# Will this change to a Trainium2 kernel pass its check?

The kernel runs 3 model parts in a row (pythia1b, helium, granmoe) on the 8 cores of one Trainium2 chip. It is written with Tile and Bass and kept as a source tree under src/, which a build step joins into one file. The check builds it, runs it in the instruction-level simulator with the race detector on, and compares the outputs with a reference. The source before the change passes.

## The change

~~~diff
--- a/src/granmoe/body.py
+++ b/src/granmoe/body.py
@@ -32,6 +32,6 @@
     finish.residual(k, 6)
 def late_rows(k):
     p_finish.open_late(k, (5, 0))
-    warm_wide(k, 6, 7, k.a["w_down"][:, 0, :512])
+    warm_wide(k, 6, 3, k.a["w_down"][:, 0, :512])
     k.pieces_late = p_finish.rows_late(k, (5, 0))
 
--- a/src/schedule.py
+++ b/src/schedule.py
@@ -48,6 +48,8 @@
         section.finish(f"bank{bank.number}", *bank.free)
     section.finish("x w_v w_q w_k h_a h_m w_up", k.up_done)
     section.finish("w_gate h_up_lo h_up_hi h_in0 h_in1 recv_b0 recv_b1", k.gate_up_done)
+    section.finish("rows_8 rows_1 row_trig trig_raw rope_tab rope_tmp junk q_t k_t v_r probs probs_t", k.gate_up_done)
+    section.finish("g_wq g_wk g_wv f_tmp send_b h_sq recv_early own_early fold_tmp", k.gate_up_done)
     section.finish("k_past", k.keys_read)
     section.finish("hid_a", k.hid_ready[0, 7])
     section.finish("mix_t", k.mixed)
@@ -113,6 +115,7 @@
     early = exchange.Job("rows_early", [row_transfer(k.a["piece_early"], k.a["rows_early"])], (k.piece_early, arrival(k, "gated")))
     exchange.to_root(k, [early])
 def end_of_layer_two(k):
+    k.pe.wait_ge(k.counts["pe"].sem, 9999)
     take(h_body.down_lane(k, 0))
     h_body.send_lane(k, 0)
 def layer_three(k):
~~~

## Review

The change adds a wait of 9999 on a pe semaphore in end_of_layer_two, releases more tiles at gate_up_done in schedule.py, and changes a warm_wide run. How does schedule.py order sections, and where does end_of_layer_two, where the new wait stands, come in that order?

~~~text
$ cat -n src/schedule.py | sed -n '1,80p'
1	from src.common import consts, exchange, store, vectors
2	from src.common.exchange import arrival, row_transfer, sent
3	from src.common.kit import take
4	from src.common.shapes import OWN
5	from src.granmoe import body as g_body
6	from src.granmoe import finish as g_finish
7	from src.granmoe import load as g_load
8	from src.granmoe import prepare
9	from src.granmoe import project
10	from src.helium import body as h_body
11	from src.helium import load as h_load
12	from src.pythia1b import load, norm, prompt, second
13	def run(k):
14	    with k.open("constants", ends=("pool",)):
15	        consts.emit(k)
16	        norm.constants(k)
17	        prepare.constants(k)
18	    with k.open("first") as section:
19	        layer_one(k)
20	        layer_two(k)
21	        finish_first(k, section)
22	        store.rows_landed(k, section, "rows_b")
23	    store.prompt_b(k)
24	    with k.open("second") as section:
25	        forget_first(k)
26	        end_of_layer_two(k)
27	        layer_three(k)
28	        store.rows_landed(k, section, "rows_early")
29	        section.finish("rows_h0", k.pieces_h[0])
30	        section.finish("rows_h1", k.pieces_h[1])
31	        section.finish("g_part recv_z", k.part_z)
32	        section.finish("g_rows", k.residual_kept)
33	        section.finish("rows_late", *k.pieces_late)
34	    store.prompt_early(k)
35	    stored(k, "rows_h0", store.helium_0)
36	    stored(k, "rows_h1", store.helium_1)
37	    stored(k, "rows_late", store.prompt_late)
38	    with k.open("final"):
39	        g_finish.fold(k, 1)
40	        exchange.all_sent(k)
41	    store.decoded(k)
42	def finish_first(k, section):
43	    section.finish("hid_b", k.keys_read)
44	    section.finish("h_hid h_root", k.joined[6])
45	    section.finish("w_o w_down recv_x", k.now("pe"))
46	    section.finish("h_down", k.now("pe"), *k.stream.marks("h_down"))
47	    for bank in k.banks[:4]:
48	        section.finish(f"bank{bank.number}", *bank.free)
49	    section.finish("x w_v w_q w_k h_a h_m w_up", k.up_done)
50	    section.finish("w_gate h_up_lo h_up_hi h_in0 h_in1 recv_b0 recv_b1", k.gate_up_done)
51	    section.finish("k_past", k.keys_read)
52	    section.finish("hid_a", k.hid_ready[0, 7])
53	    section.finish("mix_t", k.mixed)
54	    section.finish("own_b", k.folded_b)
55	    section.finish("f_q f_k f_v", k.weights_folded)
56	    section.finish("keys_t", k.keys_repeated)
57	    section.finish("recv_y0 recv_y1", k.h_in_ready[1, 7])
58	    section.finish("y_last", k.kept)
59	    section.finish("v_past v_stage0 v_stage1 v_stage2 v_stage3", k.values_made)
60	    section.finish("recv_z", k.parts_cleared)
61	    section.finish("g_x g_mix", k.cleared)
62	    section.finish("x_own", k.small["rest"].now())
63	    section.finish("rows_2", k.small["biases"].now())
64	    section.finish_loads("g_wo")
65	    section.finish("send_h", k.now("act"))
66	def forget_first(k):
67	    k.hid_ready, k.joined = {key: None for key in k.hid_ready}, [None] * 7
68	    k.mixed = k.folded_early = k.keys_repeated = k.cleared = k.kept = None
69	def stored(k, rows, out):
70	    with k.open(rows) as section:
71	        store.rows_landed(k, section, rows)
72	    out(k)
73	def layer_one(k):
74	    for sp_half, act_half in zip(load.prompt(k, 0), load.prompt(k, 1)):
75	        k.stream.load(k.sp, *sp_half)
76	        k.stream.load(k.act, *act_half)
77	    vectors.load_gains(k)
78	    vectors.load_small(k)
79	    k.stream.feed(load.projections(k) + load.up(k) + load.out(k))
80	    vectors.load_own(k)
~~~

The wait stands before down_lane in section second, and the releases sit in finish_first at section first's end; the part calling end_of_layer_two is run line 26. What are k.pe and k.counts in src/common/kit.py, and where does it take its sections from?

~~~text
$ cat -n src/common/kit.py | sed -n '1,39p'
1	from itertools import islice
2	from concourse import mybir
3	from src.common.order import ENGINES, Bank, Count, Section, hold
4	from src.common.stream import Stream
5	ALU = mybir.AluOpType
6	ACT = mybir.ActivationFunctionType
7	class Kit:
8	    def __init__(self, tc, arena, ins, outs):
9	        self.tc, self.nc, self.a, self.ins, self.outs = tc, tc.nc, arena, ins, outs
10	        self.pe, self.act, self.dve = tc.nc.tensor, tc.nc.scalar, tc.nc.vector
11	        self.pool, self.sp = tc.nc.gpsimd, tc.nc.sync
12	        self.counts = {name: Count(self, "count_" + name) for name in ENGINES}
13	        self.banks = [Bank(b) for b in range(8)]
14	        self.section, self.seen = None, {}
15	        self.stream = Stream(self)
16	        self.small = {name: Count(self, "small_" + name, step=16) for name in ("gains", "trig", "biases", "rest")}
17	        self.loaded, self.ports, self.squared = {}, {}, ()
18	    def all_counts(self):
19	        return [*self.counts.values(), *self.stream.slots, *self.small.values()]
20	    def open(self, name, ends=("pe", "act", "dve")):
21	        return Section(self, name, ends)
22	    def hold(self, engine, *marks):
23	        hold(self, engine, marks)
24	    def done(self, engine, inst):
25	        return self.counts[engine].mark(inst)
26	    def settle(self, engine, inst):
27	        mark = self.done(engine, inst)
28	        self.hold(getattr(self, engine), mark)
29	        return mark
30	    def now(self, engine):
31	        return self.counts[engine].now()
32	    def bank(self, number):
33	        self.hold(self.pe, *self.banks[number].free)
34	        self.banks[number].free = ()
35	    def release(self, number, *marks):
36	        self.banks[number].free += marks
37	def take(steps, n=99):
38	    for _ in islice(steps, n):
39	        pass
~~~

The wait uses k.counts["pe"].sem and the releases use a section object whose definition has not been seen. How does src/common/order.py define the counts, the increments and their waits?

~~~text
$ cat -n src/common/order.py | sed -n '1,77p'
1	from typing import NamedTuple
2	ENGINES = ("pe", "act", "dve", "pool", "sp")
3	class Mark(NamedTuple):
4	    sem: object
5	    value: int
6	    section: str | None
7	class Count:
8	    def __init__(self, k, name, step=1):
9	        self.k, self.sem, self.step, self.value = k, k.tc.alloc_semaphore(name), step, 0
10	    def mark(self, inst):
11	        inst.then_inc(self.sem, self.step)
12	        self.value += self.step
13	        return self.now()
14	    def now(self):
15	        return Mark(self.sem, self.value, self.k.section.name)
16	class Bank:
17	    def __init__(self, number):
18	        self.number, self.free = number, ()
19	class Past(dict):
20	    def __missing__(self, name):
21	        return None
22	class Section:
23	    def __init__(self, k, name, ends):
24	        self.k, self.name, self.ends, self.finished = k, name, ends, {}
25	    def finish(self, names, *marks):
26	        for name in names.split():
27	            self.finished[name] = marks
28	    def finish_loads(self, names):
29	        for name in names.split():
30	            self.finished[name] = self.k.stream.marks(name)
31	    def __enter__(self):
32	        k = self.k
33	        assert k.section is None
34	        k.section, k.seen = self, {}
35	        for count in k.all_counts():
36	            count.value = 0
37	        for bank in k.banks:
38	            bank.free = ()
39	        k.a.touched.clear()
40	        k.loaded = Past()
41	        self.done = {}
42	        k.tc.no_sync_barrier()
43	        self.critical = k.tc.tile_critical(name=self.name, done=self.done)
44	        self.critical.__enter__()
45	        return self
46	    def __exit__(self, kind, value, trace):
47	        k = self.k
48	        if kind is None:
49	            self.list_done()
50	        k.section = None
51	        stop = self.critical.__exit__(kind, value, trace)
52	        if kind is None:
53	            k.tc.no_sync_barrier()
54	        return stop
55	    def list_done(self):
56	        k = self.k
57	        ends = [k.counts[name].now() for name in self.ends if k.counts[name].value]
58	        lists = {(m.sem, m.value): [] for marks in self.finished.values() for m in marks}
59	        free = {f"bank{b.number}": b.free for b in k.banks}
60	        for name in sorted(k.a.touched):
61	            marks = self.finished.get(name) or free.get(name) or ends
62	            for mark in marks:
63	                assert mark.section == self.name, f"{name}: finished at a mark of section {mark.section}"
64	                lists.setdefault((mark.sem, mark.value), []).append(k.a.whole(name))
65	        for c in k.all_counts():
66	            if c.value:
67	                lists.setdefault((c.sem, c.value), [])
68	        self.done.update(lists)
69	def hold(k, engine, marks):
70	    for mark in marks:
71	        if mark is None:
72	            continue
73	        assert mark.section in (None, k.section.name), f"a mark of section {mark.section} is waited for in {k.section.name}"
74	        key = (id(engine), id(mark.sem))
75	        if k.seen.get(key, 0) < mark.value:
76	            engine.wait_ge(mark.sem, mark.value)
77	            k.seen[key] = mark.value
~~~

In order.py a mark holds a semaphore, a value and a section name; Count.mark adds an increment to an instruction, the counted value is set to 0 on entering a section, and hold emits wait_ge; the raw wait bypasses k.seen. list_done takes the marks given to finish for a touched tile ahead of the end marks, and enters the marks of each finish as keys of done= (order.py 58-68). Open hazards: an unreachable 9999 wait on pe, and tiles freed at gate_up_done while still read. Which docs lines speak of wait_ge or of a deadlock?

~~~text
$ grep -rnE 'wait_ge|deadlock|never be met|never reach|hang' docs
(library or docs, not printed)
~~~

schedule.py line 10 imports src/helium/body.py as h_body, whose down_lane follows the new wait. Which pe work precedes gate_up_done there, and what does down_lane call?

~~~text
$ cat -n src/helium/body.py | sed -n '1,51p'
1	from src.common import exchange
2	from src.common.exchange import arrival, sent
3	from src.common.fold import to_rows
4	from src.common.shapes import EARLY
5	from src.helium import down, gate_up, norm
6	from src.pythia1b import finish
7	DOWN_BANKS = (0, 1, 2, 3)
8	EARLY_BANK, ROOT_BANK = 1, 7
9	LAST_BANK = 7
10	def squares(k, lane):
11	    norm.squares(k, lane, sent(k, "part_b0"), sent(k, "part_b1"))
12	def inputs(k):
13	    k.h_in_ready = {}
14	    for lane in range(2):
15	        norm.scale_input(k, lane)
16	    norm.add_squares(k)
17	def gate_and_up(k):
18	    k.joined, k.gated = [None] * 7, [None] * 7
19	    k.act.preload_act_table_set("natural_log_exp_and_others")
20	    opened = finish.residual(k, "early", EARLY_BANK)
21	    filled = gate_up.together(k, (0, 1, 2))
22	    k.folded_early = finish.fold_early(k, EARLY_BANK, opened)
23	    norm.root(k, ROOT_BANK)
24	    k.act.preload_act_table_set("silu_and_others")
25	    gate_up.scale(k, 0, filled)
26	    gate_up.scale(k, 1, filled)
27	    for f in range(4):
28	        gate_up.join(k, f)
29	        gate_up.scale(k, f + 2, filled if f == 0 else gate_up.single(k, f + 2))
30	    early_rows(k)
31	    gate_up.join(k, 4)
32	    gate_up.join(k, 5)
33	    gate_up.scale(k, 6, gate_up.single(k, 6))
34	    gate_up.join(k, 6)
35	    k.gate_up_done = k.now("pe")
36	def early_rows(k):
37	    (k.piece_early,) = to_rows(k, k.a["own_early"], [(slice(0, EARLY), k.a["piece_early"])], EARLY_BANK, ("act",), k.folded_early)
38	def down_first(k):
39	    for d in range(3):
40	        down.product(k, d, DOWN_BANKS[d], range(6))
41	    for d in range(8):
42	        bank = LAST_BANK if d == 7 else DOWN_BANKS[d % 4]
43	        down.keep_part(k, d, bank, down.product(k, d, bank, range(6, 7) if d < 3 else range(7)), "act")
44	def down_lane(k, lane):
45	    for n, d in enumerate(range(8 + lane, 16, 2)):
46	        bank = DOWN_BANKS[n % 4]
47	        down.keep_part(k, d, bank, down.product(k, d, bank, range(7)), "dve" if n % 2 else "act")
48	        yield
49	def send_lane(k, lane):
50	    send = exchange.lane_of(k.a["send_h"], lane)
51	    exchange.scatter(k, f"part_h{lane}", send, k.a[f"recv_h{lane}"], k.now("act"), k.now("dve"), arrival(k, "gated"))
~~~

The body.py lines showed gate_up_done as k.now("pe"), taken behind the call of gate_up.join for index 6. The docs grep pointed to docs/SKILL.md line 168, which names the Tile page's Critical sections part. Which lines of that page state how tile_critical treats semaphores, values and done?

~~~text
$ grep -rnE tile_critical docs/trainium-docs/programming-models/02-tile.md
(library or docs, not printed)
~~~

The grep pointed to programming-models/02-tile.md lines 118 to 140 on raw Bass bodies and done=. What do lines 116 to 180 say of a section's waits, of done= and of a semaphore's value on entry?

~~~text
$ cat -n docs/trainium-docs/programming-models/02-tile.md | sed -n '116,180p'
(library or docs, not printed)
~~~

The Tile page's lines 116 to 180 say that, in a section with done=, a body's wait_ge with a constant value on a semaphore listed there is raised by what that semaphore had counted at entry; list_done (order.py 65-67) lists each count that was raised in the section. The tiles g_wq, g_wk, g_wv and f_tmp are released at gate_up_done by the change. Which engines in src/granmoe/prepare.py read and write them?

~~~text
$ cat -n src/granmoe/prepare.py | sed -n '1,74p'
1	from concourse import bass_isa
2	from src.common.consts import diagonal
3	from src.common.kit import ALU
4	from src.common.shapes import P
5	from src.granmoe.config import COLUMNS, HEAD, LANES, NEW, PAST, ROWS, SEQS, TILES
6	from src.granmoe.load import STAGES
7	from src.pythia1b.plan import GAIN_G
8	GROUP = 3
9	def constants(k):
10	    k.settle("pool", k.pool.memset(k.a["pick_biases"], 1.0))
11	    k.pool.memset(k.a["pick_biases"][0:1, :], 0.0)
12	    parity, pick = k.a["parity"], k.a["pick_new"]
13	    k.settle("pool", k.pool.memset(parity, 0.0))
14	    k.settle("pool", k.pool.memset(parity[0:64, :, 0, :], 1.0))
15	    k.settle("pool", k.pool.memset(parity[64:128, :, 1, :], 1.0))
16	    k.settle("pool", k.pool.memset(pick, 0.0))
17	    k.settle("pool", diagonal(k, pick, NEW, 1.0, step=0))
18	def transpose_keys(k, group, bank):
19	    k.bank(bank)
20	    k.hold(k.pe, k.loaded["k_past"])
21	    out = k.a.bf16(bank, P, GROUP, LANES, ROWS)
22	    for g in range(GROUP):
23	        for lane in range(LANES):
24	            for parity in range(2):
25	                b = 2 * (group * GROUP + g) + parity
26	                keys = k.a["k_past"][:, b, HEAD * lane : HEAD * (lane + 1)]
27	                half = out[HEAD * parity : HEAD * (parity + 1), g, lane, :]
28	                last = k.pe.transpose(half, keys, k.a["ident"][:ROWS, :ROWS])
29	    k.keys_read = k.done("pe", last)
30	    return k.keys_read
31	def keep_keys(k, group, bank, transposed, engine):
32	    on, copy = (k.dve, k.dve.tensor_copy) if engine == "dve" else (k.act, k.act.copy)
33	    k.hold(on, transposed)
34	    pairs = k.a["keys_t"][:, group * GROUP : (group + 1) * GROUP, :PAST]
35	    k.release(bank, k.done(engine, copy(pairs, k.a.bf16(bank, P, GROUP, PAST))))
36	def repeat_keys(k):
37	    k.hold(k.pool, *k.keys_made)
38	    k.keys_repeated = k.done("pool", k.pool.tensor_copy(k.a["keys_t"][:, :, PAST:], k.a["keys_t"][:, :, : COLUMNS - PAST]))
39	def load_library(k):
40	    k.settle("pool", k.pool.partition_all_reduce(k.a["row_sum"][:, 0, :], k.a["row_max"][:, 0, :], P, bass_isa.ReduceOp.max))
41	def clear_parts(k):
42	    k.hold(k.pool, k.gate_up_done)
43	    k.parts_cleared = k.settle("pool", k.pool.memset(k.a["recv_z"], 0.0))
44	def sort_values(k):
45	    k.hold(k.dve, k.gate_up_done)
46	    for n, seqs in enumerate(STAGES):
47	        k.hold(k.dve, k.loaded[f"v_stage{n}"])
48	        source = k.a[f"v_stage{n}"].rearrange("p b (l e) -> p l b e", l=LANES)
49	        sorted_ = k.a["v_past"].rearrange("p l (b e) -> p l b e", b=SEQS)[:, :, seqs, :]
50	        k.values_made = k.done("dve", k.dve.tensor_copy(sorted_, source))
51	def _turned(k, w, out):
52	    by_cos, by_sin = (k.a["f_tmp"][:, n, :].rearrange("p (d h e) -> p d h e", d=TILES, h=2) for n in range(2))
53	    k.hold(k.dve, k.now("dve"))
54	    for n, product in enumerate((by_cos, by_sin)):
55	        trig = k.a["g_trig"][:, n, :].unsqueeze(1).unsqueeze(1).broadcast_to([P, TILES, 2, 32])
56	        yield k.done("dve", k.dve.tensor_tensor(product, w.rearrange("p d (h e) -> p d h e", h=2), trig, ALU.mult))
57	    c, s = by_cos, by_sin
58	    k.hold(k.dve, k.now("dve"))
59	    yield k.done("dve", k.dve.tensor_tensor(c[:, :, 0, :], c[:, :, 0, :], s[:, :, 1, :], ALU.subtract))
60	    yield k.done("dve", k.dve.tensor_tensor(c[:, :, 1, :], c[:, :, 1, :], s[:, :, 0, :], ALU.add))
61	    k.hold(k.dve, k.now("dve"))
62	    yield from _gained(k, k.a["f_tmp"][:, 0, :].rearrange("p (d m) -> p d m", d=TILES), out)
63	def _gained(k, w, out):
64	    gain = k.a["gains"][:, GAIN_G : GAIN_G + TILES].unsqueeze(2).broadcast_to([P, TILES, HEAD])
65	    for copy in range(2):
66	        yield k.done("dve", k.dve.tensor_tensor(out[:, :, copy * HEAD : (copy + 1) * HEAD], w, gain, ALU.mult))
67	def fold_weights(k):
68	    k.hold(k.dve, k.biases_made, k.loaded["g_wq"])
69	    for g in range(2):
70	        yield from _turned(k, k.a["g_wq"][:, :, g * HEAD : (g + 1) * HEAD], k.a["f_q"][:, :, g, :])
71	    k.hold(k.dve, k.loaded["g_wk"])
72	    yield from _turned(k, k.a["g_wk"], k.a["f_k"])
73	    k.hold(k.dve, k.loaded["g_wv"])
74	    yield from _gained(k, k.a["g_wv"], k.a["f_v"])
~~~

f_tmp and g_wq are used by dve. The third part of the change is in late_rows, where warm_wide changes its bank from 7 to 3. Which banks does src/granmoe/body.py use around late_rows?

~~~text
$ cat -n src/granmoe/body.py | sed -n '1,36p'
1	from src.common.fold import to_rows
2	from src.common.kit import take
3	from src.common.shapes import OWN
4	from src.common.warm import warm_wide
5	from src.granmoe import attend, finish, project
6	from src.helium import body as h_body
7	from src.helium import finish as h_finish
8	from src.pythia1b import finish as p_finish
9	from src.pythia1b import second
10	FILL = 2
11	def decode(k, lane_1):
12	    k.act.preload_act_table_set("natural_log_exp_and_others")
13	    late, lane_0 = second.down_late(k, (0, 1, 2, 3)), h_finish.fold_on_dve(k, 0)
14	    squared = project.inputs(k, 6)
15	    take(lane_1)
16	    h_body.send_lane(k, 1)
17	    project.root(k, 4, squared)
18	    projected = project.products(k, 5)
19	    take(late, FILL)
20	    project.keep(k, 5, projected)
21	    scored = attend.scores(k, 4)
22	    powers = attend.powers(k, 4, attend.top(k, 4, scored))
23	    take(late)
24	    k.late_parts = k.now("act")
25	    take(lane_0)
26	    folded = h_finish.fold(k, 1, 0)
27	    attend.sums(k, (6, 5), powers)
28	    halves = [(slice(96 * n, 96 * n + 96), k.a[f"rows_h{n}"][:, :OWN]) for n in range(2)]
29	    k.pieces_h = to_rows(k, k.a["own_h"], halves, 2, ("act", "dve"), folded, k.folded_h)
30	    mixed = attend.mix(k, 1)
31	    k.part_z = attend.output(k, 4, mixed)
32	    finish.residual(k, 6)
33	def late_rows(k):
34	    p_finish.open_late(k, (5, 0))
35	    warm_wide(k, 6, 7, k.a["w_down"][:, 0, :512])
36	    k.pieces_late = p_finish.rows_late(k, (5, 0))
~~~

Line 4 of src/granmoe/body.py imports warm_wide from src/common/warm.py. Does it take the bank through k.bank, so that bank 3's readers are waited for?

~~~text
$ cat -n src/common/warm.py | sed -n '1,9p'
1	from src.common.shapes import P
2	def warm(k, count, bank=0):
3	    k.bank(bank)
4	    for _ in range(count):
5	        k.pe.matmul(k.a.f32(bank, P, P), k.a["ident"], k.a["ones"], start=True, stop=True)
6	def warm_wide(k, count, bank, moving):
7	    k.bank(bank)
8	    for _ in range(count):
9	        k.pe.matmul(k.a.f32(bank, P, 512), k.a["ident"], moving, start=True, stop=True)
~~~

warm_wide takes its bank with k.bank, which holds pe for the bank's free marks, so bank 3's readers are waited for. The lines of src/helium/body.py showed that down_lane uses down.product and keep_part. Which engines in src/helium/down.py wait for pe in the first steps after the new wait?

~~~text
$ cat -n src/helium/down.py | sed -n '1,23p'
1	from src.common.shapes import HALF, P
2	from src.helium.config import HID_TILES, tile_rows
3	FIRST = 168
4	def product(k, d, bank, hidden):
5	    i, j = divmod(d, 2)
6	    if hidden[0] == 0:
7	        k.bank(bank)
8	    out = k.a.f32(bank, P, HALF)
9	    for f in hidden:
10	        k.hold(k.pe, k.loaded[f"h_down{f}"], k.joined[f])
11	        rows = tile_rows(f)
12	        cols = k.a["h_down"][:rows, f, :].rearrange("p (i q j) -> p i j q", i=8, j=2)[:, i, j, :]
13	        last = k.pe.matmul(out, cols, k.a["h_hid"][:rows, f, :], start=f == 0, stop=f == HID_TILES - 1)
14	    return k.done("pe", last)
15	def keep_part(k, d, bank, filled, name):
16	    engine, copy = (k.dve, k.dve.tensor_copy) if name == "dve" else (k.act, k.act.copy)
17	    out = k.a.f32(bank, P, HALF)
18	    k.hold(engine, filled)
19	    if d < 8:
20	        k.shared = k.done(name, copy(k.a["send_x"][:, 24 * d : 24 * d + 24], out[:, FIRST:]))
21	    kept = k.done(name, copy(k.a["send_h"][:, d, :], out))
22	    k.release(bank, kept)
23	    return kept
~~~

keep_part holds act and dve for pe marks. Still open: the release of the other tiles at gate_up_done in its full detail. Does the raw wait of 9999 on pe stop the changed kernel?

## Verdict

1. The change adds a raw pe wait at 9999 on the pe count, at the start of end_of_layer_two, releases more tiles at gate_up_done, and moves warm_wide from bank 7 to bank 3.
2. Before, pe went straight to down_lane, and the kernel's own pe waits came from hold in order.py 69-77, with values taken from marks. The new wait bypasses hold.
3. kit.py 12 gives the pe count step 1, and kit.py 25 increments it at a mark. down.py 13-14 marks the pe matmul behind the wait. The Tile page says that, in a section with done=, a constant wait_ge of the body on a listed semaphore is raised by what it had counted at entry, and order.py 65-67 lists the pe count, so earlier increments do not meet it. The pe marks of this section stand behind the wait on the same engine.
4. keep_part (down.py 18) holds act and dve for these marks, so they likely stop too.
5. Bank 3: warm.py 7 calls k.bank, which holds pe for the bank's free marks (kit.py 33), so its readers are waited for.
6. Releases: list_done (order.py 61) swaps the end marks for gate_up_done. f_tmp and g_wq are used by dve (prepare.py 51-74); the wait that puts that dve work before gate_up_done was not read, so a data race there stays open.
7. The wait weighs most: deadlock. A value limit in the build is not excluded.

Forecast: deadlock.

## The check

~~~text
tile_stack_pythia1b_helium_granmoe.py: 42 modules, 1699 lines
E   concourse.bass_interp.DeadlockException: Deadlock detected!
Core 6 deadlocked waiting for Sem101 (count_pe), sem=105 is_ge 107 in I-6983
Core 6 deadlocked waiting for Sem101 (count_pe), sem=105 is_ge 10104 in I-6963
Core 6 deadlocked waiting for Sem101 (count_pe), sem=105 is_ge 106 in I-6973
Core 6 deadlocked waiting for Sem102 (count_act), sem=108 is_ge 110 in I-6995
Core 6 deadlocked waiting for Sem144 (arrived_rows_h0), sem=0 is_ge 80 in I-6492
(cores stuck: [0, 1, 2, 3, 4, 5, 6, 7]; every core's waits and its program are in check.log)
1 failed
~~~

## Finding the cause

The run answered that the wait stops the kernel: Core 6 stands in I-6963 at count_pe 105 against 10104. Which check.log lines show I-6963 and its neighbours, and so the source line of that wait?

~~~text
$ grep -rnE 'I-6963|Core [0-7] deadlocked.*10104' check.log
19: Core 6 deadlocked waiting for Sem101 (count_pe), sem=105 is_ge 10104 in instruction I-6963
1643: Core 0 deadlocked waiting for Sem101 (count_pe), sem=105 is_ge 10104 in instruction I-6963
1931: Core 1 deadlocked waiting for Sem101 (count_pe), sem=105 is_ge 10104 in instruction I-6963
2276: Core 2 deadlocked waiting for Sem101 (count_pe), sem=105 is_ge 10104 in instruction I-6963
2323: Core 3 deadlocked waiting for Sem101 (count_pe), sem=105 is_ge 10104 in instruction I-6963
2370: Core 4 deadlocked waiting for Sem101 (count_pe), sem=105 is_ge 10104 in instruction I-6963
2892: Core 7 deadlocked waiting for Sem101 (count_pe), sem=105 is_ge 10104 in instruction I-6963
2970: Core 5 deadlocked waiting for Sem101 (count_pe), sem=105 is_ge 10104 in instruction I-6963
~~~

The releases added at gate_up_done were left open in the verdict. Which lines of src set or wait for weights_folded, folded_early and squared, which tie the f_tmp, fold_tmp and h_sq work to the pe order?

~~~text
$ grep -rnE 'weights_folded|folded_early|k\.squared|fold_weights' src
src/schedule.py:57:    section.finish("f_q f_k f_v", k.weights_folded)
src/schedule.py:70:    k.mixed = k.folded_early = k.keys_repeated = k.cleared = k.kept = None
src/schedule.py:107:    exchange.signal(k, "read", k.kept, *k.squared, k.h_in_ready[1, 7])
src/schedule.py:109:    k.stream.feed(g_load.values(k), k.folded_early, k.h_in_ready[1, 7], *k.squared, k.kept, k.keys_read, sent(k, "rows_b"))
src/pythia1b/second.py:14:    for _ in prepare.fold_weights(k):
src/pythia1b/second.py:16:    k.weights_folded = k.now("dve")
src/pythia1b/second.py:27:    k.hold(k.dve, k.weights_folded)
src/pythia1b/second.py:28:    k.hold(k.act, k.weights_folded)
src/granmoe/prepare.py:67:def fold_weights(k):
src/helium/body.py:22:    k.folded_early = finish.fold_early(k, EARLY_BANK, opened)
src/helium/body.py:37:    (k.piece_early,) = to_rows(k, k.a["own_early"], [(slice(0, EARLY), k.a["piece_early"])], EARLY_BANK, ("act",), k.folded_early)
src/helium/norm.py:15:    k.squared += (k.done("act", k.act.activation(k.a["h_sq"][:, lane], k.a[f"recv_y{lane}"], ACT.Square)),)
src/helium/norm.py:19:    k.hold(k.dve, *k.squared)
~~~

gate_up_done is taken behind the call of gate_up.join 6, and the waits in gate_up.py have not been read. Which waits does src/helium/gate_up.py put on pe, so that dve work such as f_tmp is finished by then?

~~~text
$ cat -n src/helium/gate_up.py | sed -n '1,44p'
1	from src.common.kit import ACT, ALU
2	from src.common.shapes import HALF
3	from src.helium.config import tile_rows
4	BANKS = (0, 2, 3, 4, 5, 6, 7)
5	def _weights(k, name, i, lane, f):
6	    if name == "w_gate":
7	        block, load = k.a["w_gate"][:, i, :], f"w_gate{i}"
8	    elif i < 6:
9	        block, load = k.a["h_up_lo"][:, i, :], f"h_up_lo{i}"
10	    else:
11	        block, load = k.a["h_up_hi"][:, i - 6, :], f"h_up_hi{i - 6}"
12	    return block.rearrange("p (j c) -> p j c", j=2)[:, lane, 128 * f : 128 * f + tile_rows(f)], k.loaded[load]
13	ORDER = [(lane, i) for lane in range(2) for i in range(6)] + [(lane, i) for i in (6, 7) for lane in range(2)]
14	def _product(k, f, which, lane, i):
15	    w, loaded = _weights(k, ("w_gate", "h_up")[which], i, lane, f)
16	    k.hold(k.pe, k.h_in_ready[lane, i], loaded)
17	    out, first, last = k.a.f32(BANKS[f], tile_rows(f), 2, HALF)[:, which, :], (lane, i) == ORDER[0], (lane, i) == ORDER[-1]
18	    return k.pe.matmul(out, w, k.a[f"h_in{lane}"][:, i, :], start=first and which == 0, stop=last, skip_group_check=True)
19	def together(k, tiles):
20	    for f in tiles:
21	        k.bank(BANKS[f])
22	    for lane, i in ORDER:
23	        for f in tiles:
24	            for which in range(2):
25	                inst = _product(k, f, which, lane, i)
26	    return k.done("pe", inst)
27	def single(k, f):
28	    k.bank(BANKS[f])
29	    for which in range(2):
30	        for lane, i in ORDER:
31	            inst = _product(k, f, which, lane, i)
32	    return k.done("pe", inst)
33	def scale(k, f, filled):
34	    rows = tile_rows(f)
35	    tmp, root = k.a[f"h_tmp{f % 2}"][:rows], k.a["h_root"][:rows].unsqueeze(1).broadcast_to([rows, 2, HALF])
36	    k.hold(k.dve, filled, k.root_ready, k.joined[f - 2] if f > 1 else None)
37	    scaled = k.done("dve", k.dve.tensor_tensor(tmp, k.a.f32(BANKS[f], rows, 2, HALF), root, ALU.mult))
38	    k.release(BANKS[f], scaled)
39	    k.hold(k.act, scaled)
40	    k.gated[f] = k.done("act", k.act.activation(tmp[:, 0, :], tmp[:, 0, :], ACT.Silu))
41	def join(k, f):
42	    tmp = k.a[f"h_tmp{f % 2}"][: tile_rows(f)]
43	    k.hold(k.dve, k.gated[f])
44	    k.joined[f] = k.done("dve", k.dve.tensor_tensor(k.a["h_hid"][: tile_rows(f), f, :], tmp[:, 0, :], tmp[:, 1, :], ALU.mult))
~~~

In gate_up.py pe holds for h_in_ready at line 16, and second.py 27 makes dve hold weights_folded, so the f_tmp work likely precedes gate_up_done; body.py 37 passes folded_early to to_rows, which holds pe for it. The check.log lines show the wait for count_pe at 10104 on each of the 8 cores. Does the kernel pass with that wait gone and the releases kept?

The check.log lines name I-6963, a wait for count_pe >= 10104, on each of the 8 cores, with count_pe at 105. The raw wait that the change put at the head of end_of_layer_two in schedule.py asks for 9999, and by the Tile page a constant wait_ge in a section with done=, on a semaphore listed there, is raised by what it had counted at entry: 9999 + 105 = 10104, so section first had left 105. The pe marks of section second come from matmuls and transposes queued on pe behind this wait, beginning with down_lane (down.py 13-14), so count_pe stays at 105. keep_part on act and dve (down.py 18) then waits for 106 and 107 of count_pe, and the rows_h0 arrival never comes. The added wait line set it off; the finish lines and the bank of warm_wide are no part of it.

~~~diff
--- a/src/schedule.py
+++ b/src/schedule.py
@@ -115,7 +115,6 @@
     early = exchange.Job("rows_early", [row_transfer(k.a["piece_early"], k.a["rows_early"])], (k.piece_early, arrival(k, "gated")))
     exchange.to_root(k, [early])
 def end_of_layer_two(k):
-    k.pe.wait_ge(k.counts["pe"].sem, 9999)
     take(h_body.down_lane(k, 0))
     h_body.send_lane(k, 0)
 def layer_three(k):
~~~

The check likely passes: pe goes on from count 105 into down_lane, the later marks are reached, and the outputs match the reference. The remaining risk is a data race from one of the tiles that the two added finish lines now release at gate_up_done.

~~~text
tile_stack_pythia1b_helium_granmoe.py: 42 modules, 1698 lines
Relative error of output 0 in the simulator: 4.123e-03
Relative error of output 1 in the simulator: 4.885e-03
Relative error of output 2 in the simulator: 4.939e-03
1 passed
~~~

## Why

The raw wait that the change put at the head of end_of_layer_two in src/schedule.py held pe at count_pe >= 10104, which is 9999 + 105, while the count stood at 105 on all 8 cores. The pe matmul whose mark would raise the count next, in product of src/helium/down.py, was queued on pe behind that wait. Core 6 also showed unmet waits for 106 and 107 of count_pe. Removing that one line made the check pass with the added finish lines and bank 3 in warm_wide kept, so the runs isolate the wait as the cause of the deadlock.

In these runs a raw pe wait for a literal 9999 ahead of the section's own pe marks failed, while the kernel held with down_lane at the head of end_of_layer_two and no such wait.

Read before the verdict: src/schedule.py:1-80, src/common/kit.py:1-39, src/common/order.py:1-77, src/helium/body.py:1-51, docs/trainium-docs/programming-models/02-tile.md:116-180, src/granmoe/prepare.py:1-74, src/granmoe/body.py:1-36, src/common/warm.py:1-9, src/helium/down.py:1-23.
